# Will this change to a Trainium2 kernel pass its check?

The kernel runs 3 model parts in a row (commandr, nemotron, minicpmd) on the 8 cores of one Trainium2 chip. It is written with Tile and Bass and kept as a source tree under src/, which a build step joins into one file. The check builds it, runs it in the instruction-level simulator with the race detector on, and compares the outputs with a reference. The source before the change passes.

## The change

~~~diff
--- a/src/commandr/layer.py
+++ b/src/commandr/layer.py
@@ -59,22 +59,33 @@
     def finish(j, r):
         add_up(k, b, j, (6, 7))
         own = b.yT[:, j, 0:NEXT]
-        r.gather(x_next[:, j, :, :], own)
+        wait = r.gather(x_next[:, j, :, :], own, held=j == 0)
         norm.add(own)
+        return wait
+    def run(jobs):
+        for _, begin, end in jobs:
+            begin()
+            end()
     mine, everyone = norm.rows_buffers()
+    scatter = lambda j: r.scatter(b.recv[j % 2][:], b.part[j % 2][:])
     with Round(k, [t[:] for t in b.recv] + [x_next[:], everyone], 7) as r:
-        for j, jobs in enumerate(pieces):
-            for _, begin, end in jobs:
-                begin()
-                end()
-            if j:
-                finish(j - 1, r)
-            r.scatter(b.recv[j % 2][:], b.part[j % 2][:])
+        run(pieces[0])
+        scatter(0)
+        run(pieces[1])
+        scatter(1)
+        added = finish(0, r)
+        run(pieces[2][:4])
+        k.stream.hold()
+        run(pieces[2][4:])
+        added()
+        scatter(2)
+        finish(1, r)
         filler.fill(4)
-        finish(NEXT_OWN - 1, r)
+        finish(2, r)
         norm.rows()
         r.gather_rows(everyone, mine)
         filler.fill(4)
+    k.stream.release(everyone.bitcast(BF)[0:1, 0:16])
 def last_piece(k, b):
     i = NEXT_OWN % 2
     with Round(k, [b.recv[i][:]], 1) as r:
--- a/src/common/exchange.py
+++ b/src/common/exchange.py
@@ -9,13 +9,15 @@
     def __exit__(self, *error):
         assert error[0] or self.used == len(self.cc.sems)
         return self.guard.__exit__(*error)
-    def _send(self, dst, src, **form):
+    def _send(self, dst, src, held=False, **form):
         sem = self.cc.sems[self.used]
         self.used += 1
         inc = self.cc.remote_dma_broadcast_einops(dst, src, remote_sem=sem, **form)
-        return self.cc.wait_inc(sem, inc, acquire=[dst])
-    def gather(self, dst, src):
-        return self._send(dst, src, repeat="R p f -> S p R f")
+        if held:
+            return lambda: self.cc.wait_inc(sem, inc, acquire=[dst], block_collective=True)
+        self.cc.wait_inc(sem, inc, acquire=[dst])
+    def gather(self, dst, src, held=False):
+        return self._send(dst, src, held, repeat="R p f -> S p R f")
     def gather_rows(self, dst, src):
         return self._send(dst, src, repeat="R p f -> S (R p) f")
     def scatter(self, dst, src):
--- a/src/nemotron/layer.py
+++ b/src/nemotron/layer.py
@@ -62,6 +62,7 @@
         k.nc.vector.tensor_copy(out=b.own1[:, j, :], in_=ps[:])
         norm.add(send[:, j, :])
     mine, everyone = norm.rows_buffers()
+    k.stream.hold()
     with Round(k, [t[:] for t in recv] + [b.x1[:], everyone], 7) as r:
         for j in range(OWN):
             mlp.project(k, b, j, (0, 1, 3), evac)
@@ -69,7 +70,6 @@
         fill(2)
         finish(0, r)
         last()
-        k.stream.hold()
         finish(1, r)
         fill(2)
         finish(2, r)
~~~

## Review

The diff changes the gather in src/commandr/layer.py so that its wait can be held back. What do the lines around that hunk show of the pieces, the finish step, the stream and the tiles x_next and recv?

~~~text
$ cat -n src/commandr/layer.py | sed -n '1,80p'
1	from src.commandr import attention, buffers, ffn, loads, norm, out, qkv, residual
2	from src.commandr.config import KT, NEXT, NEXT_OWN, OWN, TOKENS, TT
3	from src.common import handover, rope
4	from src.common.exchange import Round
5	from src.common.hw import BF, P
6	from src.common.vectors import Vectors
7	def spread(tile):
8	    pairs = tile.rearrange("t (a b) -> t a b", b=2)
9	    return [pairs[:, :, 0], pairs[:, :, 1]]
10	def start(k, prompt):
11	    b = buffers.make(k)
12	    b.vectors = Vectors(k, "c", {"gain": k.ins["commandr_g_a"]})
13	    k.stream.push(prompt)
14	    b.angles = rope.Angles(k, "c", {n: k.ins[f"commandr_{n}"] for n in ("cos", "sin")}, TOKENS, spread)
15	    return b
16	def project(k, b):
17	    prompt = [[k.stream[f"c.x{tt}.{i}"] for i in range(2)] for tt in range(TT)]
18	    norm.normalize(k, 0, prompt[0])
19	    b.gain = b.vectors.turn(4)["gain"]
20	    for tt, x in enumerate(prompt):
21	        proj = qkv.Projection(k, b, tt, ((0, 1), (2, 3))[tt % 2])
22	        flip = lambda i: norm.flip(k, tt, x, b.hT, b.gain, i, 6 + i // norm.STEP % 2)
23	        flip(0)
24	        flip(8)
25	        proj.step(0)
26	        flip(16)
27	        proj.step(8)
28	        flip(24)
29	        k.stream.free(*(f"c.x{tt}.{i}" for i in range(2)))
30	        if tt:
31	            qkv.rotate(k, b, tt - 1, (4, 5))
32	        if tt < TT - 1:
33	            norm.normalize(k, tt + 1, prompt[tt + 1])
34	        proj.step(16)
35	        if tt == 0:
36	            b.cos, b.sin = b.angles.turn(5)
37	        proj.step(24)
38	        proj.evacuate()
39	def feed(k, b, between):
40	    b.xcol = residual.load(k)
41	    chunks = ffn.steps(k, b, ((2, 3), (0, 1)))
42	    next(chunks)
43	    qkv.rotate(k, b, TT - 1, (4, 5))
44	    next(chunks)
45	    for _ in attention.steps(k, b):
46	        next(chunks)
47	    b.xT = k.arena.get("c.xT", [P, OWN, TOKENS], BF)
48	    residual.flip(k, b.xcol, b.xT, 4)
49	    between()
50	    for _ in chunks:
51	        pass
52	    buffers.make_out(k, b)
53	def add_up(k, b, j, banks):
54	    ps = handover.fold(k, banks[j % len(banks)], b.recv[j % 2], [b.xT[:, j, :]])
55	    k.nc.scalar.copy(out=b.yT[:, j, :], in_=ps[:])
56	def hand_over(k, b, x_next, norm, filler):
57	    pieces = [out.piece(k, b, j, (1, 2, 3)) for j in range(NEXT_OWN)]
58	    filler.add(out.piece(k, b, NEXT_OWN, (4, 5)))
59	    def finish(j, r):
60	        add_up(k, b, j, (6, 7))
61	        own = b.yT[:, j, 0:NEXT]
62	        r.gather(x_next[:, j, :, :], own)
63	        norm.add(own)
64	    mine, everyone = norm.rows_buffers()
65	    with Round(k, [t[:] for t in b.recv] + [x_next[:], everyone], 7) as r:
66	        for j, jobs in enumerate(pieces):
67	            for _, begin, end in jobs:
68	                begin()
69	                end()
70	            if j:
71	                finish(j - 1, r)
72	            r.scatter(b.recv[j % 2][:], b.part[j % 2][:])
73	        filler.fill(4)
74	        finish(NEXT_OWN - 1, r)
75	        norm.rows()
76	        r.gather_rows(everyone, mine)
77	        filler.fill(4)
78	def last_piece(k, b):
79	    i = NEXT_OWN % 2
80	    with Round(k, [b.recv[i][:]], 1) as r:
~~~

The diff gives _send in src/common/exchange.py a held form with block_collective. What does the whole file show of the semaphores, the Round guard and the other senders?

~~~text
$ cat -n src/common/exchange.py | sed -n '1,60p'
1	from src.common.hw import GROUP
2	class Round:
3	    def __init__(self, k, outs, sends):
4	        self.k, self.used = k, 0
5	        self.guard = k.tc.collective(replica_groups=GROUP, shared_outs=list(outs), sems=sends)
6	    def __enter__(self):
7	        self.cc = self.guard.__enter__()
8	        return self
9	    def __exit__(self, *error):
10	        assert error[0] or self.used == len(self.cc.sems)
11	        return self.guard.__exit__(*error)
12	    def _send(self, dst, src, **form):
13	        sem = self.cc.sems[self.used]
14	        self.used += 1
15	        inc = self.cc.remote_dma_broadcast_einops(dst, src, remote_sem=sem, **form)
16	        return self.cc.wait_inc(sem, inc, acquire=[dst])
17	    def gather(self, dst, src):
18	        return self._send(dst, src, repeat="R p f -> S p R f")
19	    def gather_rows(self, dst, src):
20	        return self._send(dst, src, repeat="R p f -> S (R p) f")
21	    def scatter(self, dst, src):
22	        return self._send(dst, src, rearrange="R p S f -> S p R f")
~~~

The diff moves or adds calls of k.stream.hold and k.stream.release. Where in src/ are hold and release defined and called, and where else is wait_inc named?

~~~text
$ grep -rnE 'hold\(|release\(|\.held|wait_inc|Round\(|\.gather|\.scatter|block_collective|class Stream|class Handover' src
src/nemotron/layer.py:61:        r.gather(b.x1[:, j, :, :], send[:, j, :])
src/nemotron/layer.py:65:    with Round(k, [t[:] for t in recv] + [b.x1[:], everyone], 7) as r:
src/nemotron/layer.py:68:            r.scatter(recv[j][:], b.part[j][:])
src/nemotron/layer.py:72:        k.stream.hold()
src/nemotron/layer.py:77:        r.gather_rows(everyone, mine)
src/nemotron/layer.py:79:    k.stream.release(everyone.bitcast(BF)[0:1, 0:16])
src/nemotron/layer.py:87:    k.stream.hold()
src/nemotron/layer.py:92:    with Round(k, [recv[:], landing], 2) as r:
src/nemotron/layer.py:93:        r.scatter(recv[:], b.partA[:].rearrange("p s j t -> p s (j t)"))
src/nemotron/layer.py:98:        r.gather(landing, b.next[:].rearrange("p j t -> p (j t)"))
src/nemotron/layer.py:100:    k.stream.release(landing[0:1, 7, 0:16])
src/nemotron/write.py:7:    with Round(k, [b.recvB[:]], 1) as r:
src/nemotron/write.py:8:        r.scatter(b.recvB[:].rearrange("p r j t -> p r (j t)"), b.partB[:].rearrange("p s j t -> p s (j t)"))
src/schedule.py:97:                n_write.scatter(k, n)
src/commandr/layer.py:62:        r.gather(x_next[:, j, :, :], own)
src/commandr/layer.py:65:    with Round(k, [t[:] for t in b.recv] + [x_next[:], everyone], 7) as r:
src/commandr/layer.py:72:            r.scatter(b.recv[j % 2][:], b.part[j % 2][:])
src/commandr/layer.py:76:        r.gather_rows(everyone, mine)
src/commandr/layer.py:80:    with Round(k, [b.recv[i][:]], 1) as r:
src/commandr/layer.py:81:        r.scatter(b.recv[i][:], b.part[i][:])
src/common/stream.py:19:class Stream:
src/common/stream.py:27:        self.held = False
src/common/stream.py:42:    def hold(self):
src/common/stream.py:43:        self.held = True
src/common/stream.py:44:    def release(self, arrival):
src/common/stream.py:45:        self.held = False
src/common/stream.py:54:        while self.queue and not self.held:
src/common/root.py:30:                cc.wait_inc(recv, total * len(pairs), acquire=outs)
src/common/exchange.py:16:        return self.cc.wait_inc(sem, inc, acquire=[dst])
src/minicpmd/mix.py:16:    with Round(k, [b.mixed[:]], 1) as r:
src/minicpmd/mix.py:17:        r.scatter(b.mixed[:], send[:].rearrange("p a (h k) b -> p (a h) (k b)", h=2))
src/minicpmd/mix.py:27:    with Round(k, [recv[:]], 1) as r:
src/minicpmd/mix.py:28:        r.gather(recv[:], send[:].rearrange("p j b -> p (j b)"))
src/minicpmd/mix.py:29:    k.stream.release(recv[0:1, 7, 0:16])
src/minicpmd/layer.py:27:    k.stream.hold()
src/minicpmd/layer.py:32:    with Round(k, [b.recv[:]], 1) as r:
src/minicpmd/layer.py:33:        r.scatter(b.recv[:], b.send[:])
src/minicpmd/layer.py:34:    k.stream.release(b.recv[0:1, 7, 0:16])
src/minicpmd/final.py:11:    with Round(k, [recv[:], b.sums[:]], 2) as r:
src/minicpmd/final.py:12:        r.scatter(recv[:], send[:].rearrange("p (s f) -> p s f", s=CORES))
(42 lines in all)
~~~

src/commandr/layer.py:59-77 shows two recv tiles used alternately before the change; src/common/exchange.py:12-16 shows one semaphore per send, with wait_inc called right after it. From src/common/stream.py:42-54, what do hold and release do to the queue and the slots?

~~~text
$ cat -n src/common/stream.py | sed -n '1,80p'
1	from src.common.hw import BF, P, width
2	class Load:
3	    def __init__(self, name, shape, source=None, store=None, clear=None):
4	        self.name, self.shape, self.source = name, shape, source
5	        self.store = store
6	        self.clear = clear
7	    @property
8	    def bytes(self):
9	        n = width(BF)
10	        for s in self.shape[1:]:
11	            n *= s
12	        return n
13	LANES = 4
14	SMALL = 8
15	DESCRIPTOR = 512
16	def cap(out):
17	    dims = [n for n in out.shape[1:] if n > 1]
18	    return {"max_dma_last_dim": DESCRIPTOR} if len(dims) == 1 and dims[0] * width(BF) % DESCRIPTOR == 0 else {}
19	class Stream:
20	    def __init__(self, k, base, size):
21	        self.k, self.base, self.size = k, base, size
22	        self.head = 0
23	        self.queue = []
24	        self.live = {}
25	        self.sems = [k.tc.alloc_semaphore(f"load{i}") for i in range(LANES)]
26	        self.small = [k.tc.alloc_semaphore(f"small{i}") for i in range(SMALL)]
27	        self.held = False
28	        self.gate = k.arena.get("k.gate", [1, 16], BF)
29	    def start(self, tile, out, source, sems=None):
30	        sems = sems or self.small
31	        sem = sems.pop(0)
32	        sems.append(sem)
33	        with self.k.tc.tile_critical(name="load", done={(sem, 16): [tile[:]]}):
34	            self.k.nc.sync.dma_start(out=out, in_=source, **cap(out)).then_inc(sem, 16)
35	    def push(self, loads):
36	        self.queue += loads
37	        self.pump()
38	    def free(self, *names):
39	        for name in names:
40	            del self.live[name]
41	        self.pump()
42	    def hold(self):
43	        self.held = True
44	    def release(self, arrival):
45	        self.held = False
46	        self.k.nc.sync.dma_start(out=self.gate[:], in_=arrival)
47	        self.pump()
48	    def room(self, nbytes):
49	        at = self.head if self.head + nbytes <= self.size else 0
50	        if any(at < end and first < at + nbytes for first, end, _ in self.live.values()):
51	            return None
52	        return at
53	    def pump(self):
54	        while self.queue and not self.held:
55	            load = self.queue[0]
56	            nbytes = -(-load.bytes // 32) * 32
57	            at = self.room(nbytes)
58	            if at is None:
59	                return
60	            self.queue.pop(0)
61	            self.head = at + nbytes
62	            tile = self.k.arena.at(load.name, load.shape, BF, self.base + at)
63	            self.live[load.name] = (at, at + nbytes, tile)
64	            if load.clear:
65	                self.k.nc.gpsimd.memset(load.clear(tile), 0.0)
66	            if load.source is not None:
67	                self.start(tile, load.store(tile) if load.store else tile[:], load.source, self.sems)
68	    def __getitem__(self, name):
69	        assert name in self.live, f"{name} is not loaded; the ring holds {sorted(self.live)}"
70	        return self.live[name][2]
71	def rows_by_partition(ap, first, last):
72	    return ap.rearrange("(p k) m -> p k m", p=P)[:, first:last, :]
73	def rows_by_tile(ap, first, last):
74	    return ap[first * P : last * P, :].rearrange("(k p) m -> p k m", p=P)
~~~

The diff passes block_collective=True to wait_inc, which the grep over src/ did not show before the change. Where do the libraries define wait_inc and that argument?

~~~text
$ grep -rnE 'block_collective|def wait_inc|def collective|def remote_dma_broadcast_einops' lib/concourse
(library or docs, not printed)
~~~

src/commandr/layer.py:54 reads the received partial sums through handover.fold and line 55 writes b.yT with the scalar engine. What does src/common/handover.py show of fold?

~~~text
$ cat -n src/common/handover.py | sed -n '1,60p'
1	from src.common.hw import CORES, F32, P
2	def fold(k, bank, recv, more=()):
3	    n = recv.shape[2]
4	    out = k.arena.bank("fold", [P, n], F32, bank)
5	    parts = [recv[:, r, :] for r in range(CORES)] + list(more)
6	    for i, part in enumerate(parts):
7	        k.nc.tensor.matmul(out[:], lhsT=k.consts.ident[:], rhs=part, start=i == 0, stop=i == len(parts) - 1)
8	    return out
~~~

src/common/handover.py:5-7 shows a fold reading every row block of a recv tile on the tensor engine. The grep pointed to lib/concourse/tile.py:607-806 for wait_inc. What do its first lines say of a slot sent again while peers may still read it?

~~~text
$ cat -n lib/concourse/tile.py | sed -n '596,675p'
(library or docs, not printed)
~~~

The same grep pointed to lib/concourse/tile.py:727-806 for wait_inc and its executed form. What does the wait hold back with and without block_collective?

~~~text
$ cat -n lib/concourse/tile.py | sed -n '676,755p'
(library or docs, not printed)
~~~

The same grep pointed to lib/concourse/tile.py:771-806, where the wait is tied to data or to later sends. Which orders does the executed wait give?

~~~text
$ cat -n lib/concourse/tile.py | sed -n '756,835p'
(library or docs, not printed)
~~~

lib/concourse/tile.py:746-774 shows that the executed wait holds this collective's later sends on Pool, and that the group deadlocks if one of those sends is in the set being awaited, or if some peer cannot make its counted send until that held send has reached it; gather 0 precedes the wait. Hazards named: recv[0] overwritten by scatter 2 before a peer's fold 0 (read loses its guard); Pool deadlock at the held wait; loads missing from the ring under hold, per src/common/stream.py:54 and 69. Which loads are pushed, read and freed, and with what ring size?

~~~text
$ grep -rnE 'stream\[|stream\.push|stream\.free|Load\(|Stream\(|hand_over|last_piece|NEXT_OWN =|^RING|\.loads?\(|filler|Filler' src
src/nemotron/layer.py:89:def hand_over(k, b, x_next, landing, first, fill):
src/nemotron/mlp.py:14:                w = k.stream[f"n.up.{c}.{kt // half * half}"][:, kt % half, o : o + P]
src/nemotron/mlp.py:18:            k.stream.free(*(f"n.up.{c}.{kt // half * half}" for c in range(0, UP, UP_COLS)))
src/nemotron/mlp.py:27:    w = k.stream[f"n.{name}.{c}"]
src/nemotron/mlp.py:36:    k.stream.free(*(f"n.o.{c}" for c in range(j * CORES * P, (j + 1) * CORES * P, OUT_COLS)))
src/nemotron/mlp.py:56:                k.stream.free(f"n.down.{tile * P // OUT_COLS * OUT_COLS}")
src/nemotron/loads.py:10:            res.append(Load(f"n.{part}.{i}", [P, KT // 2, cols], rows_by_tile(k.ins[f"nemotron_w_{part}"], i, i + KT // 2)))
src/nemotron/loads.py:14:    return [Load(f"n.o.{c}", [P, HEADS, OUT_COLS], rows_by_tile(w[:, c : c + OUT_COLS], 0, HEADS)) for c in range(0, D, OUT_COLS)]
src/nemotron/loads.py:20:            res.append(Load(f"n.up.{c}.{i}", [P, KT // 2, UP_COLS], rows_by_tile(w[:, c : c + UP_COLS], i, i + KT // 2)))
src/nemotron/loads.py:24:    return [Load(f"n.down.{c}", [P, UT, OUT_COLS], rows_by_tile(w[:, c : c + OUT_COLS], 0, UT)) for c in range(0, D, OUT_COLS)]
src/nemotron/qkv.py:6:    return k.stream[f"n.{part}.{kt // HALF * HALF}"][:, kt % HALF, cols]
src/nemotron/qkv.py:19:    k.stream.free(*(f"n.{part}.{i}" for part in "qkv" for i in (0, HALF)))
src/schedule.py:12:from src.common.filler import Filler
src/schedule.py:35:    k.stream = Stream(k, at, size)
src/schedule.py:42:        filler = Filler()
src/schedule.py:43:        fill = filler.fill
src/schedule.py:47:        k.stream.push(head[2:])
src/schedule.py:52:        k.stream.push(c_loads.ffn(k) + sum((c_loads.out(k, j) for j in range(C_OWN)), []))
src/schedule.py:53:        k.stream.push(n_loads.qkv(k) + n_loads.proj(k) + n_loads.up(k) + n_loads.down(k))
src/schedule.py:55:        k.stream.push(m_loads.queries(k) + caches[0] + caches[1] + m_loads.mix(k) + caches[2] + caches[3] + m_loads.ffn(k))
src/schedule.py:68:        commandr.hand_over(k, c, n.x0, norm, filler)
src/schedule.py:72:        filler.drain()
src/schedule.py:73:        commandr.last_piece(k, c)
src/schedule.py:76:            filler.add(c_write.flips(k, c, (5,)))
src/schedule.py:79:        filler.drain()
src/schedule.py:87:            filler.add(queries.absorb_weights(k, m, 6))
src/schedule.py:88:            filler.add(n_mlp.down_rest(k, n, (6, 7)))
src/schedule.py:92:        nemotron.hand_over(k, n, m.x, landing[:], save, fill)
src/schedule.py:96:                filler.drain()
src/commandr/config.py:14:NEXT_OWN = 3
src/commandr/layer.py:13:    k.stream.push(prompt)
src/commandr/layer.py:17:    prompt = [[k.stream[f"c.x{tt}.{i}"] for i in range(2)] for tt in range(TT)]
src/commandr/layer.py:29:        k.stream.free(*(f"c.x{tt}.{i}" for i in range(2)))
src/commandr/layer.py:40:    b.xcol = residual.load(k)
src/commandr/layer.py:56:def hand_over(k, b, x_next, norm, filler):
src/commandr/layer.py:58:    filler.add(out.piece(k, b, NEXT_OWN, (4, 5)))
src/commandr/layer.py:73:        filler.fill(4)
src/commandr/layer.py:77:        filler.fill(4)
src/commandr/layer.py:78:def last_piece(k, b):
src/commandr/ffn.py:11:            halves = [k.stream[f"c.{part}.{c}.{i}"] for i in (0, KT // 2)]
(78 lines in all)
~~~

src/schedule.py:52-55 showed the push order Command R out, then Nemotron qkv, proj, up, down; the ring size was not shown. Which lines give the ring's size, the widths of those loads, and the return of out.piece?

~~~text
$ grep -rnE '^(KT|HEADS|OUT_COLS|UP_COLS|UT|OWN|NEXT|D|UP|HALF|STEP|K_OUT)\b.*=|^[A-Z_, ]+ = |size =|def (out|proj|piece|down|up|qkv)\(|return|c\.out|k\.stream\[' src/commandr
src/commandr/norm.py:4:STEP = transpose.BLOCKS
src/commandr/config.py:3:NAME = "commandr"
src/commandr/config.py:4:TOKENS = 384
src/commandr/config.py:5:TT = TOKENS // P
src/commandr/config.py:6:D = 4096
src/commandr/config.py:7:KT = D // P
src/commandr/config.py:8:HEADS = 4
src/commandr/config.py:9:E = 128
src/commandr/config.py:10:FF = 7168 // CORES
src/commandr/config.py:11:FT = FF // P
src/commandr/config.py:12:NEXT = 192
src/commandr/config.py:13:OWN = 4
src/commandr/config.py:14:NEXT_OWN = 3
src/commandr/config.py:15:COLS = 512
src/commandr/config.py:16:EPS = 1e-5
src/commandr/config.py:17:SCALE = 0.088388348
src/commandr/config.py:18:ATTENTION = SimpleNamespace(HEADS=HEADS, TOKENS=TOKENS, SCALE=SCALE)
src/commandr/layer.py:9:    return [pairs[:, :, 0], pairs[:, :, 1]]
src/commandr/layer.py:15:    return b
src/commandr/layer.py:17:    prompt = [[k.stream[f"c.x{tt}.{i}"] for i in range(2)] for tt in range(TT)]
src/commandr/plan.py:4:BUFFERS = {
src/commandr/plan.py:15:    **pack(LOW, [(f"c.{name}{i}", CORES * TOKENS * 2, "c.out0", "c.sum") for name in ("part", "recv") for i in range(2)]),
src/commandr/plan.py:38:            ("c.mixT", HEADS * TOKENS * 2, "start", "c.out1"),
src/commandr/plan.py:39:            ("c.hidT", FT * TOKENS * 2, "start", "c.out1"),
src/commandr/plan.py:44:    **pack(LOW + 59.25, [("c.yT", OWN * TOKENS * 2, "c.out0", "c.write")]),
src/commandr/attention.py:5:    return softmax.steps(k, ATTENTION, b.qT[:], b.kT[:], b.v, b.mixT, b.soft, b.p, b.pT, banks)
src/commandr/ffn.py:3:CHUNK = 16
src/commandr/ffn.py:4:CHUNK_US = 3.15
src/commandr/ffn.py:11:            halves = [k.stream[f"c.{part}.{c}.{i}"] for i in (0, KT // 2)]
src/commandr/loads.py:4:QKV_STEP = 8
src/commandr/loads.py:7:    return [Load(f"c.x{tt}.{i}", [P, D // 2], x[:, i * D // 2 : (i + 1) * D // 2]) for i in range(2)]
src/commandr/loads.py:8:def qkv(k, i):
src/commandr/loads.py:13:    return out
src/commandr/loads.py:17:    return x[0] + groups[0] + groups[1] + x[1] + groups[2] + groups[3] + x[2]
src/commandr/loads.py:26:    return out
src/commandr/loads.py:27:def out(k, j):
src/commandr/loads.py:34:    return res
src/commandr/qkv.py:13:        w_q, w_k, w_v = (k.stream[f"c.{part}.{i}"] for part in "qkv")
src/commandr/out.py:5:TILE_US = 2.2
src/commandr/out.py:9:    w_o, w_down = k.stream[f"c.o.{c}"], k.stream[f"c.down.{c}"]
(46 lines in all)
~~~

src/schedule.py:35-92 is where the stream is made and both hand-overs are called. Which ring size is set, what runs between the two hand-overs, and which norm is passed to the Command R one?

~~~text
$ cat -n src/schedule.py | sed -n '24,100p'
24	from src.nemotron import loads as n_loads
25	from src.nemotron import mlp as n_mlp
26	from src.nemotron import write as n_write
27	from src.nemotron.config import EPS, NEXT, OWN, TOKENS
28	from src.nemotron.config import TT as N_TT
29	from src.nemotron.plan import BUFFERS as NEMOTRON
30	def setup(tc, ins, outs, stack):
31	    k = SimpleNamespace(tc=tc, nc=tc.nc, ins=ins, outs=outs)
32	    k.root = tc.nc.sync.partition_id() < 1
33	    k.arena = Arena(tc, stack, {**SHARED, **COMMANDR, **NEMOTRON, **MINICPMD})
34	    at, size, _, _ = k.arena.plan["ring"]
35	    k.stream = Stream(k, at, size)
36	    stack.enter_context(tc.manual_schedule())
37	    k.consts = Consts(k, (EPS, M_EPS))
38	    return k
39	def run(tc, ins, outs):
40	    with ExitStack() as stack:
41	        k = setup(tc, ins, outs, stack)
42	        filler = Filler()
43	        fill = filler.fill
44	        norms.tables(k)
45	        head = c_loads.start(k)
46	        c = commandr.start(k, head[:2])
47	        k.stream.push(head[2:])
48	        n, m = nemotron.constants(k), minicpmd.constants(k)
49	        c.angles.widen()
50	        k.consts.more()
51	        k.consts.crot = k.consts.selection("crot", P, rope.interleaved)
52	        k.stream.push(c_loads.ffn(k) + sum((c_loads.out(k, j) for j in range(C_OWN)), []))
53	        k.stream.push(n_loads.qkv(k) + n_loads.proj(k) + n_loads.up(k) + n_loads.down(k))
54	        caches = [m_loads.cache(k, s) for s in range(SEQ)]
55	        k.stream.push(m_loads.queries(k) + caches[0] + caches[1] + m_loads.mix(k) + caches[2] + caches[3] + m_loads.ffn(k))
56	        k.pid = k.nc.gpsimd.partition_id()
57	        n.angles.widen()
58	        k.consts.nrot = k.consts.selection("nrot", P, rope.halves(32))
59	        m.turn = turn.make(k, m.tables)
60	        commandr.project(k, c)
61	        def constants():
62	            nemotron.turn_constants(k, n, 5)
63	            minicpmd.turn_constants(k, m, 4)
64	        commandr.feed(k, c, constants)
65	        norms.tables(k)
66	        n.x0 = k.arena.get("n.x0", [P, OWN, CORES, TOKENS], BF)
67	        norm = nemotron.column_norm(k, 0)
68	        commandr.hand_over(k, c, n.x0, norm, filler)
69	        n.own0 = c.yT
70	        nemotron.normalize(k, n, n.x0, norm, "a", 1, fill)
71	        nemotron.attend(k, n, fill)
72	        filler.drain()
73	        commandr.last_piece(k, c)
74	        def last():
75	            commandr.add_up(k, c, 3, (4,))
76	            filler.add(c_write.flips(k, c, (5,)))
77	        norm = nemotron.column_norm(k, 2)
78	        nemotron.middle(k, n, norm, last, fill)
79	        filler.drain()
80	        c_write.send(k, c)
81	        nemotron.normalize(k, n, n.x1, norm, "m", 3, fill)
82	        send = lambda: None
83	        def save():
84	            for tt in range(TT):
85	                c_write.save(k, c, outs[0], tt)
86	            minicpmd.prepare(k, m)
87	            filler.add(queries.absorb_weights(k, m, 6))
88	            filler.add(n_mlp.down_rest(k, n, (6, 7)))
89	        nemotron.feed(k, n, send)
90	        m.x = k.arena.get("m.x", [P, OWN, CORES, NEXT], BF)
91	        landing = k.arena.get("m.xin", [P, CORES, OWN * NEXT], BF)
92	        nemotron.hand_over(k, n, m.x, landing[:], save, fill)
93	        fill(6)
94	        def turn_cache(s):
95	            if s == 0:
96	                filler.drain()
97	                n_write.scatter(k, n)
98	            if s < SEQ:
99	                for job in cache.flips(k, s, (6, 7)):
100	                    job[1]()
~~~

src/schedule.py:36 sets a manual schedule, and lines 52-53 push Command R out before Nemotron qkv and proj. Neither result gave the ring size, the load widths or the return of out.piece, so load presence under hold stays open. The recv[0] and Pool hazards are closed on printed lines. Does the changed kernel pass the check?

## Verdict

1. The diff puts scatter 1 ahead of fold 0, executes gather 0's wait on Pool before scatter 2, and holds the load stream over the later part of the Command R round and, with the hold moved ahead of it, over the whole 7-send Nemotron round.
2. The weightiest risk is scatter 2 overwriting recv[0] before a peer's fold 0 (src/common/handover.py:5-7) has read it. Formerly finish(0) preceded scatter 1, whose arrivals fold 1 needed before gather 1 and scatter 2.
3. Now each peer folds recv[0], copies the sum to b.yT (src/commandr/layer.py:54-55) and sends it in gather 0. The wait counts those arrivals; lib/concourse/tile.py:746-749 keeps scatter 2 behind it. This closes the race.
4. Deadlock: in the diff each core issues scatter 0, scatter 1 and gather 0 before the wait, and fold 0 needs scatter 0 alone. Scatter 2 belongs to another set, so no cycle forms.
5. Counts: src/common/exchange.py:13-14 takes a fresh slot per send; three scatters, three gathers and the rows gather make 7, the Round's number. The counts are closed.
6. recv[1] is sent again in last_piece, in a new Round (src/commandr/layer.py:78-81).
7. Still open: ring size, load presence under hold, and whether out.piece returns a list that can be sliced. Held loads are placed and started later (src/common/stream.py:54), and one read while still held would fail the assert at line 69; release pumps before Nemotron attends (src/schedule.py:68-71). Trouble is likely absent, so this is weighed as small.

Forecast: passes.

## The check

~~~text
tile_stack_commandr_nemotron_minicpmd.py: 51 modules, 1960 lines
Relative error of output 0 in the simulator: 4.578e-03
Relative error of output 1 in the simulator: 8.330e-03
Relative error of output 2 in the simulator: 8.889e-03
1 passed
~~~

## What the pass rests on

The changed kernel passed with relative errors of 4.578e-03, 8.330e-03 and 8.889e-03; that output does not show which order mattered. Scatter 2 into the peers' recv[0] rests on the executed wait for gather 0. Does the kernel still pass when that wait is a marker that executes nothing?

The executed wait on gather 0's slot holds scatter 2 on Pool until every core has sent gather 0, hence until each peer's fold 0 has read recv[0]. With a plain marker, scatter 2 reads part[0] and needs nothing that gather 0 delivered. A core ahead of its peers may then write their recv[0] while their fold 0 still has to read it, with no order between the two, so the race detector should stop the run.

~~~diff
--- a/src/common/exchange.py
+++ b/src/common/exchange.py
@@ -14,7 +14,7 @@
         self.used += 1
         inc = self.cc.remote_dma_broadcast_einops(dst, src, remote_sem=sem, **form)
         if held:
-            return lambda: self.cc.wait_inc(sem, inc, acquire=[dst], block_collective=True)
+            return lambda: self.cc.wait_inc(sem, inc, acquire=[dst])
         self.cc.wait_inc(sem, inc, acquire=[dst])
     def gather(self, dst, src, held=False):
         return self._send(dst, src, held, repeat="R p f -> S p R f")
~~~

The build should succeed and the run should end in a data race: RaceCondition on c.recv0, between a peer's scatter 2 write and the matmul reads of fold 0 on the receiving core.

~~~text
tile_stack_commandr_nemotron_minicpmd.py: 51 modules, 1960 lines
E   concourse.bass_interp.WorkerRaceCondition: Worker process crashed during simulation: 1 (exit code 1), 2 (exit code 1), 3 (exit code 1), 4 (exit code 1), 5 (exit code 1), 6 (exit code 1), 7 (exit code 1), 8 (exit code 1)
E   Worker 1 raised bass_rust.RaceCondition: Multi-core race on c_recv0_191_2118: prior op issued by core 0, current op issued by core 7 (detected on core 0)
E   WRITE(c_recv0_191_2118) without proper synchronization with prior op READ(c_recv0_191_2118) which is core 0 PE instruction #2790, but this WRITE is only synchronized with core 0 PE instructions through #2598.
E   Prior Instruction I-2394 :  PE Matmult out=[dt.float32@fold_223_2386_set:[[384, 128], [1, 384]]] in=[dt.bfloat16@c_recv0_191_2118_set+2688:[[3072, 128], [1, 384]], dt.bfloat16@k_ident_3_108_set:[[128, 128], [1, 128]]] start_tensor_calc=False stop_tensor_calc=False tile_size=(128, 128) tile_position=(0, 0) ldweights=False  layer=timed_kernel
E   Current Instruction I-2512 :  PL RemoteDMABroadcastHostgenTriggerAnt wait:S[Activation_88]>=94 out=[dt.bfloat16@c_recv0_191_2118_set:[[3072, 128], [1, 3072]]] in=[dt.bfloat16@c_part0_189_2116_set:[[3072, 128], [1, 3072]]] contiguous_bytes=768 remote_sem=116 remote_sem_name=collective_3_88 local_sem_update=SyncUpdate(sync_type='semaphore', id=133, ant_name='DMAHOSTGEN0_88', update_mode='sem-add-imm', update_value=16, update_reg=None) src_stride_d=768 src_stride_i=262144 src_stride_j=0 dst_stride_s=768 dst_stride_i=262144 dst_stride_j=0 dim_i=128 dim_j=1 dst_shared=False cce=0 cce_dtype=0 replica_group_size=8 port_peer_only=False  layer=timed_kernel
E   Prior READ AP: PhysicalAccessPattern(ap=[[3072, 128], [1, 384]], offset=2688, dtype=dt.bfloat16, dynamic_ap_info=None, memref='c_recv0_191_2118', memsetref='c_recv0_191_2118_set', shape_register=None, bass_ap=None)
E   Current WRITE AP: PhysicalAccessPattern(ap=[[3072, 128], [1, 384]], offset=2688, dtype=dt.bfloat16, dynamic_ap_info=None, memref='c_recv0_191_2118', memsetref='c_recv0_191_2118_set', shape_register=None, bass_ap=None)
E   Shadow view of prior READ:678
E   Shadow view of current WRITE:678
E   Prior Instruction Traceback:
E     File "test_sim_stack_commandr_nemotron_minicpmd.py", line 1161, in test_tile_stack_commandr_nemotron_minicpmd
E       _rtest()
E     File "test_sim_stack_commandr_nemotron_minicpmd.py", line 867, in test_tile_stack_commandr_nemotron_minicpmd
E       _ret = tile_stack_commandr_nemotron_minicpmd_kernel(tc, ins, outs)
E     File "src/main.py:5, in tile_stack_commandr_nemotron_minicpmd_kernel
E       schedule__run(tc, ins, outs)
E     File "src/schedule.py:68, in schedule__run
E       commandr_layer__hand_over(k, c, n.x0, norm, filler)
E     File "src/commandr/layer.py:76, in commandr_layer__hand_over
E       added = finish(0, r)
E     File "src/commandr/layer.py:60, in finish
E       commandr_layer__add_up(k, b, j, (6, 7))
E     File "src/commandr/layer.py:54, in commandr_layer__add_up
E       ps = common_handover__fold(k, banks[j % len(banks)], b.recv[j % 2], [b.xT[:, j, :]])
E     File "src/common/handover.py:7, in common_handover__fold
E       k.nc.tensor.matmul(out[:], lhsT=k.consts.ident[:], rhs=part, start=i == 0, stop=i == len(parts) - 1)
E   Current Instruction Traceback:
E     File "test_sim_stack_commandr_nemotron_minicpmd.py", line 1161, in test_tile_stack_commandr_nemotron_minicpmd
E       _rtest()
E     File "test_sim_stack_commandr_nemotron_minicpmd.py", line 867, in test_tile_stack_commandr_nemotron_minicpmd
E       _ret = tile_stack_commandr_nemotron_minicpmd_kernel(tc, ins, outs)
E     File "src/main.py:5, in tile_stack_commandr_nemotron_minicpmd_kernel
E       schedule__run(tc, ins, outs)
E     File "src/schedule.py:68, in schedule__run
E       commandr_layer__hand_over(k, c, n.x0, norm, filler)
E     File "src/commandr/layer.py:81, in commandr_layer__hand_over
E       scatter(2)
E     File "src/commandr/layer.py:70, in <lambda>
E       scatter = lambda j: r.scatter(b.recv[j % 2][:], b.part[j % 2][:])
E     File "src/common/exchange.py:24, in scatter
...
E       trigger = self.tc.nc.gpsimd.remote_dma_broadcast_einops(
E     File "concourse/bass.py", line 830, in remote_dma_broadcast_einops
E   (The other workers' errors are in this exception's `raised`, and on stderr.)
1 failed
~~~

## Why

In src/commandr/layer.py, scatter 2 writes the peers' recv[0], which fold 0 (src/common/handover.py:5-7) reads on each core. Gather 0 sends columns of b.yT, written from fold 0's sum, and in the changed kernel added() makes Pool wait for its arrivals before scatter 2. With block_collective=True taken out of src/common/exchange.py, the run failed with RaceCondition on c_recv0: core 7's scatter 2 against core 0's fold 0 matmul. That isolates the executed wait; no run isolates the hold placements. In these versions, a second write into the peers' recv[0] held where it followed arrivals that each peer sent after its fold 0, through scatter 1 and fold 1 before the change and the executed wait after it, and failed where neither chain stood.

Read before the verdict: src/commandr/layer.py:1-80, src/common/exchange.py:1-60, src/common/stream.py:1-80, src/common/handover.py:1-60, lib/concourse/tile.py:596-675, lib/concourse/tile.py:676-755, lib/concourse/tile.py:756-835, src/schedule.py:24-100.
